# Will this change to a Trainium2 kernel pass its check?

The kernel runs 3 model parts in a row (swinl, fnetl, tinyllama) on the 8 cores of one Trainium2 chip. It is written with Tile and Bass and kept as a source tree under src/, which a build step joins into one file. The check builds it, runs it in the instruction-level simulator with the race detector on, and compares the outputs with a reference. The source before the change passes.

## The change

~~~diff
--- a/src/common/weights.py
+++ b/src/common/weights.py
@@ -12,6 +12,8 @@
     def view(self, net, lo, hi):
         full = net.ins[self.source][0 : self.tiles * P, self.block]
         return full.rearrange("(k p) n -> p k n" if self.major == "tile" else "(p k) n -> p k n", p=P)[:, lo:hi, :]
+    def clear(self, net):
+        net.nc.gpsimd.memset(net.tile(f"{self.name}.rest")[self.rest :, 0, :], 0.0)
     def load(self, net, i):
         if i == len(self.parts):
             tile = net.tile(f"{self.name}.rest")
@@ -25,6 +27,6 @@
         return [self.load(net, i) for i in range(len(self.parts) + bool(self.rest))]
     def at(self, net, k, cols=slice(None)):
         if k == self.tiles:
-            return net[f"{self.name}.rest"][0 : self.rest, 0, cols]
+            return net[f"{self.name}.rest"][:, 0, cols]
         return net[f"{self.name}.{k // self.step}"][:, k % self.step, cols]
 
--- a/src/fnetl/load.py
+++ b/src/fnetl/load.py
@@ -20,5 +20,8 @@
         transpose_blocks(nc, bank, [rows[:, m, j * P : (j + 1) * P] for m in range(c.IN_TILES)], net["ident"])
         crit, rest = by_owner(bank[:].rearrange("p m t -> p (m t)"))
         for dst, src in ((first[:, j, i, :, 0 : c.CRIT], crit), (first[:, j, i, :, c.CRIT :], rest)):
-            nc.vector.tensor_scalar(dst, src, -1.0 if i else 1.0, None, ALU.mult)
+            if j % 2:
+                nc.scalar.mul(dst, src, -1.0 if i else 1.0)
+            else:
+                nc.vector.tensor_scalar(dst, src, -1.0 if i else 1.0, None, ALU.mult)
 
--- a/src/fnetl/norm.py
+++ b/src/fnetl/norm.py
@@ -53,7 +53,7 @@
     for slot in range(-(-c.CRIT0 // 128)):
         lo = slot * 128
         k = min(128, c.CRIT0 - lo)
-        made.append(net.nc.sync.dma_start(out[lo : lo + k, :], rows[:k, slot, :]))
-    made.append(net.nc.sync.dma_start(out[c.CRIT0 :, :], net["f_rows_c"][: c.S - c.CRIT0, :]))
+        made.append(net.nc.scalar.dma_start(out[lo : lo + k, :], rows[:k, slot, :]))
+    made.append(net.nc.scalar.dma_start(out[c.CRIT0 :, :], net["f_rows_c"][: c.S - c.CRIT0, :]))
     after(net.tc, made[0], net.first["finish"], "rows of the FNet layer leave behind the last all-to-all")
 
--- a/src/fnetl/plan.py
+++ b/src/fnetl/plan.py
@@ -3,7 +3,7 @@
 def plan_fnetl(plan):
     add = plan.add
     for name in ("cos", "sin"):
-        add(f"f_{name}", [P, c.IN_TILES, c.S], BF, "s_attn", "s_down")
+        add(f"f_{name}", [P, c.IN_TILES, c.S], BF, "s_attn", "f_mix")
     add("f_first", [P, c.IN_TILES, 2, 8, c.OWN], BF, "s_up", "f_mix")
     c.CD.plan(plan, "s_attn", "f_mix")
     c.SD.plan(plan, "s_attn", "f_mix")
--- a/src/fnetl/run.py
+++ b/src/fnetl/run.py
@@ -3,25 +3,28 @@
 from src.common.filler import Filler, Warm, drive, warm
 from src.common.tables import preload
 from src.common.views import flat
-from src.fnetl import config as f_config, mix as f_mix, mlp as f_mlp, norm as f_norm
+from src.fnetl import config as f_config, load as f_load, mix as f_mix, mlp as f_mlp, norm as f_norm
 from src.swinl.run import send_rows
 from src.tinyllama import config as t_config, load as t_load, mlp as t_mlp
 def fnet(net, stream):
     ex, y = net.ex, net["s_y"]
     count = ex.turn("x", net["f_x"][:], y[:])
     ex.wait("x", count, net["f_x"][:])
-    warm(net, 14)
+    for i in range(2):
+        f_load.build_first(net, i)
+    warm(net, 8)
     f_mix.mix_tokens(net)
     count = ex.turn("pq", net["f_pq_in"][:], net["f_pq"][:])
     ex.wait("pq", count, net["f_pq_in"][:])
     warm(net, 10)
     z = f_mix.mix_features(net)
+    t_mlp.clear(net)
     stream.issue("down_0", t_load.load_down(net, t_config.BLOCKS[:2]), gate=net.first["features"])
     drive(f_norm.norm_a(net, z), Warm(net))
     for n in "cr":
         every, h = net[f"f_h_all_{n}"], net[f"f_h_{n}"]
         count = ex.gather("h" + n, flat(every), h[:].rearrange("p k t -> p (k t)"))
-        ex.wait("h" + n, count, every[:], block=n == "c")
+        ex.wait("h" + n, count, every[:])
     f_norm.residual(net)
     warm(net, 8)
     for steps in (f_mlp.up_steps(net, "c"), f_mlp.down_steps(net, "c")):
@@ -35,6 +38,10 @@
     drive(chain(norm, t_mlp.norm(net)), rest)
     count = ex.gather("tn", flat(net["t_xn"]), net["t_send"][:].rearrange("p k t -> p (k t)"))
     ex.wait("tn", count, net["t_xn"][:])
+    mine = net.tile("f_mine_c")[: f_config.CRIT, :]
+    f_norm.turn_out(net, "c", mine)
+    count = ex.gather_rows("tx", net["f_rows_c"][: 8 * f_config.CRIT, :], mine)
+    ex.wait("tx", count, net["f_rows_c"][:])
     rest.rest()
     preload(net, ACT.Silu)
     send_part(net, "r", block=True)
@@ -44,10 +51,6 @@
     count = ex.turn("f" + n, flat(net[f"f_got_{n}"]), flat(net[f"f_part_{n}"]))
     ex.wait("f" + n, count, net[f"f_got_{n}"][:], block=block)
 def hand_over(net):
-    ex, mine = net.ex, net.tile("f_mine_c")[: f_config.CRIT, :]
-    f_norm.turn_out(net, "c", mine)
-    count = ex.gather_rows("tx", net["f_rows_c"][: 8 * f_config.CRIT, :], mine)
-    ex.wait("tx", count, net["f_rows_c"][:])
     yield 0
     yield from f_norm.norm_b(net, "r")
     yield 0
--- a/src/swinl/run.py
+++ b/src/swinl/run.py
@@ -64,8 +64,6 @@
     s_mlp.up(net, 1)
     s_mlp.own(net, 0)
     last.turn(net)
-    for i in range(2):
-        f_load.build_first(net, i)
     net.nc.gpsimd.memset(net.tile("f_pq")[:], 0.0)
     s_mlp.up(net, 0)
     for n in range(2):
--- a/src/tinyllama/mlp.py
+++ b/src/tinyllama/mlp.py
@@ -14,12 +14,16 @@
     for k in range(c.KD):
         dst, src = h[:, k, :].rearrange("p (r t) -> p r t", r=8), every[:, :, k % c.IN_K, :]
         gain = net.vec.col(net, "tinyllama_g_m", k)
-        if k % 4 == 3:
+        if k in (2, 5, 8, 11, 13, 15):
             nc.scalar.mul(dst, src, gain)
         else:
             nc.vector.tensor_scalar(dst, src, gain, None, ALU.mult)
+def clear(net):
+    net.nc.gpsimd.memset(net.tile("t_hid")[c.H % 128 :, len(c.NT) - 1, :], 0.0)
+    for w in c.WD:
+        w.clear(net)
 def hidden(net):
-    nc, h, hid = net.nc, net["t_h"], net.tile("t_hid")
+    nc, h, hid = net.nc, net["t_h"], net["t_hid"]
     for i, (lo, n) in enumerate(c.NT):
         banks, gate = [], net.tile(f"t_gate{i % 2}")
         for w in (c.WG, c.WU):
@@ -32,7 +36,7 @@
 def down(net, s):
     nc, hid, part = net.nc, net["t_hid"], net.tile("t_part")
     bank, block, lo = net.banks.f32(c.OUT), c.WD[s * c.OUT // c.BLOCK], s * c.OUT % c.BLOCK
-    accumulate(nc, bank[: c.T, :], [(hid[:n, i, :], block.at(net, i, slice(lo, lo + c.OUT))) for i, (_, n) in enumerate(c.NT)])
+    accumulate(nc, bank[: c.T, :], [(hid[:, i, :], block.at(net, i, slice(lo, lo + c.OUT))) for i in range(len(c.NT))])
     (nc.vector.tensor_copy if s % 2 else nc.scalar.copy)(part[: c.T, s, :], bank[: c.T, :])
 def finish(net):
     nc, got, ident = net.nc, net["t_got"], net["ident"][: c.T, : c.T]
--- a/src/tinyllama/plan.py
+++ b/src/tinyllama/plan.py
@@ -10,7 +10,7 @@
     add("t_h", [P, c.KD, c.T], BF, "t_norm", "t_up")
     for i in range(2):
         add(f"t_gate{i}", [P, c.T], F32, "t_up", "t_up")
-    add("t_hid", [P, len(c.NT), c.T], BF, "t_up", "t_down")
+    add("t_hid", [P, len(c.NT), c.T], BF, "f_mix", "t_down")
     add("t_part", [P, 8, c.OUT], BF, "t_down", "t_down")
 def receive_tinyllama(plan, first):
     plan.add("t_xn", [P, 8, c.IN_K, c.OWN], BF, first, "t_up")
~~~

## Review

The diff moves t_hid to live from f_mix, lengthens the lives of f_cos and f_sin from s_down to f_mix, and reads all partitions of the last .rest and t_hid slices in down. Starting from the hunk in src/tinyllama/plan.py: which phases do the t_hid tile and its weight neighbours have?

~~~text
$ cat -n src/tinyllama/plan.py | sed -n '1,40p'
1	from src.common.base import BF, F32, P
2	from src.tinyllama import config as c
3	def plan_tinyllama(plan):
4	    add = plan.add
5	    c.WG.plan(plan, "s_proj", "t_up")
6	    c.WU.plan(plan, "s_up", "t_up")
7	    for w in c.WD:
8	        w.plan(plan, "f_mix", "t_down")
9	    add("t_send", [P, c.IN_K, c.OWN], BF, "f_end", "t_norm")
10	    add("t_h", [P, c.KD, c.T], BF, "t_norm", "t_up")
11	    for i in range(2):
12	        add(f"t_gate{i}", [P, c.T], F32, "t_up", "t_up")
13	    add("t_hid", [P, len(c.NT), c.T], BF, "t_up", "t_down")
14	    add("t_part", [P, 8, c.OUT], BF, "t_down", "t_down")
15	def receive_tinyllama(plan, first):
16	    plan.add("t_xn", [P, 8, c.IN_K, c.OWN], BF, first, "t_up")
17	    plan.add("t_got", [P, 8, c.OUT], BF, first, "t_end")
18	    plan.add("t_y_all", [P, 8, c.OUT], BF, first, "t_end")
19	    return ["t_xn", "t_got", "t_y_all"]
~~~

Lines 7-8 show that the WD weights live from f_mix to t_down; line 13 starts t_hid at t_up, which the diff changes to f_mix. These lines do not show the .rest tiles. The hunk in src/common/weights.py adds clear: how are .rest tiles sized and filled, and which rows does load write?

~~~text
$ cat -n src/common/weights.py | sed -n '1,40p'
1	from src.common.base import BF, P
2	class Weight:
3	    def __init__(self, name, source, tiles, cols, step, major="tile", rest=0, first=0):
4	        self.name, self.source, self.tiles, self.cols, self.step = name, source, tiles, cols, step
5	        self.major, self.rest, self.block = major, rest, slice(first, first + cols)
6	        self.parts = [(k, min(k + step, tiles)) for k in range(0, tiles, step)]
7	    def plan(self, plan, born, dies):
8	        for i, (lo, hi) in enumerate(self.parts):
9	            plan.add(f"{self.name}.{i}", [P, hi - lo, self.cols], BF, born, dies)
10	        if self.rest:
11	            plan.add(f"{self.name}.rest", [P, 1, self.cols], BF, born, dies)
12	    def view(self, net, lo, hi):
13	        full = net.ins[self.source][0 : self.tiles * P, self.block]
14	        return full.rearrange("(k p) n -> p k n" if self.major == "tile" else "(p k) n -> p k n", p=P)[:, lo:hi, :]
15	    def load(self, net, i):
16	        if i == len(self.parts):
17	            tile = net.tile(f"{self.name}.rest")
18	            return tile, tile[0 : self.rest, 0, :], net.ins[self.source][self.tiles * P :, self.block]
19	        lo, hi = self.parts[i]
20	        tile = net.tile(f"{self.name}.{i}")
21	        return tile, tile[:], self.view(net, lo, hi)
22	    def chunks(self, net):
23	        return [net[f"{self.name}.{i}"] for i in range(len(self.parts))]
24	    def loads(self, net):
25	        return [self.load(net, i) for i in range(len(self.parts) + bool(self.rest))]
26	    def at(self, net, k, cols=slice(None)):
27	        if k == self.tiles:
28	            return net[f"{self.name}.rest"][0 : self.rest, 0, cols]
29	        return net[f"{self.name}.{k // self.step}"][:, k % self.step, cols]
~~~

Lines 16-18 give rows 0 to rest - 1 of the .rest tile as the load's destination, and lines 10-11 plan the tile with all P partitions; both load and the new clear fetch it with net.tile. The hunk in src/tinyllama/mlp.py uses c.H, c.NT and c.WD: what are the value of rest, the partition start, and the shapes in src/tinyllama/config.py?

~~~text
$ cat -n src/tinyllama/config.py | sed -n '1,30p'
1	from src.common.base import ALL, CORES
2	from src.common.weights import Weight
3	T, D, HID = 96, 2048, 5632
4	OWN = T // CORES
5	KD = D // 128
6	IN_K = 8
7	H = HID // CORES
8	NT = [(i * 128, min(128, H - i * 128)) for i in range(-(-H // 128))]
9	OUT = D // CORES
10	EPS = 1e-06
11	SHARDS = {"tinyllama_w_gate": (None, ALL), "tinyllama_w_up": (None, ALL), "tinyllama_w_down": (ALL, None)}
12	VECTORS = [("tinyllama_g_m", D)]
13	WG = Weight("t_wg", "tinyllama_w_gate", KD, H, 4)
14	WU = Weight("t_wu", "tinyllama_w_up", KD, H, 4)
15	BLOCK = 512
16	WD = [Weight(f"t_wd{q}", "tinyllama_w_down", H // 128, BLOCK, H // 128, rest=H % 128, first=q * BLOCK) for q in range(D // BLOCK)]
17	SLOTS = [4, 5, 6, 7, 1, 2, 3, 0]
18	BLOCKS = list(dict.fromkeys(s * OUT // BLOCK for s in SLOTS))
~~~

The .rest rows are known, but not what repeated net.tile fetches mean. From net.tile, net[...], net.first and Stream.issue in the diff: where are the tile pool, its placement, the stream and the gather helpers defined in src/?

~~~text
$ grep -rnE 'def (tile|__getitem__|issue|gather|gather_rows|turn|wait|after|place|add|plan|first|drive|drain|first_|fit|receive_\w+)\b|t_hid|f_rows_c|"tx"|\bfirst\[' src
src/swinl/plan.py:39:def receive_swinl(plan, first):
src/swinl/attend.py:29:def turn(net, t, g):
src/schedule.py:19:EXCHANGES = ["att", "h2", "part0", "part1", "y", "x", "pq", "hc", "hr", "fc", "fr", "tn", "tx", "fy", "tp", "ty"]
src/common/filler.py:25:def drive(chain, filler):
src/common/arena.py:8:    def add(self, name, shape, dtype, born, dies, at=None):
src/common/arena.py:13:    def place(self):
src/common/arena.py:36:    def tile(self, name):
src/common/stream.py:7:    def issue(self, name, loads, gate=None, queue=None):
src/common/order.py:7:def after(tc, later, earlier, reason):
src/common/vectors.py:11:    def plan(self, plan, first, last):
src/common/vectors.py:26:    def turn(self, net):
src/common/vectors.py:46:    def plan(self, plan, first, last):
src/common/weights.py:7:    def plan(self, plan, born, dies):
src/common/exchange.py:14:    def gather(self, name, every, mine):
src/common/exchange.py:16:    def gather_rows(self, name, every, mine):
src/common/exchange.py:18:    def turn(self, name, got, sent):
src/common/exchange.py:20:    def wait(self, name, count, *buffers, block=False):
src/common/net.py:14:    def __getitem__(self, name):
src/common/net.py:16:    def tile(self, name):
src/tinyllama/mlp.py:22:    nc, h, hid = net.nc, net["t_h"], net.tile("t_hid")
src/tinyllama/mlp.py:33:    nc, hid, part = net.nc, net["t_hid"], net.tile("t_part")
src/tinyllama/mlp.py:43:    x = net["f_rows_c"][: c.T, ds((net.pid % 4) * c.OUT, c.OUT)]
src/tinyllama/mlp.py:44:    net.first["finish"] = nc.vector.tensor_tensor(net["t_y_all"][: c.T, 0, :], bank[: c.T, :], x, ALU.add)
src/tinyllama/plan.py:13:    add("t_hid", [P, len(c.NT), c.T], BF, "t_up", "t_down")
src/tinyllama/plan.py:15:def receive_tinyllama(plan, first):
src/build.py:181:    def place(name):
src/fnetl/mix.py:13:        accumulate(nc, bank[:], [(tiles[j], first[:, j, i]) for j in range(c.IN_TILES)])
src/fnetl/norm.py:24:    net.first["norm_" + n] = accumulate(net.nc, bank[:], [(net["ident"][:], got[:, r]) for r in range(8)])
src/fnetl/norm.py:57:    made.append(net.nc.sync.dma_start(out[c.CRIT0 :, :], net["f_rows_c"][: c.S - c.CRIT0, :]))
src/fnetl/norm.py:58:    after(net.tc, made[0], net.first["finish"], "rows of the FNet layer leave behind the last all-to-all")
src/fnetl/plan.py:29:def receive_fnetl(plan, first):
src/fnetl/plan.py:35:    plan.add("f_rows_c", [P, c.D], BF, first, "t_end")
src/fnetl/plan.py:37:    return ["f_x", "f_pq_in", "f_h_all_c", "f_h_all_r", "f_got_c", "f_got_r", "f_rows_c", "f_rows_r"]
src/fnetl/run.py:19:    stream.issue("down_0", t_load.load_down(net, t_config.BLOCKS[:2]), gate=net.first["features"])
src/fnetl/run.py:34:    stream.issue("down_1", t_load.load_down(net, t_config.BLOCKS[2:]), gate=net.first["norm_c"])
src/fnetl/run.py:49:    count = ex.gather_rows("tx", net["f_rows_c"][: 8 * f_config.CRIT, :], mine)
src/fnetl/run.py:50:    ex.wait("tx", count, net["f_rows_c"][:])
src/fnetl/load.py:22:        for dst, src in ((first[:, j, i, :, 0 : c.CRIT], crit), (first[:, j, i, :, c.CRIT :], rest)):
~~~

config.py lines 3-16 give H = 5632/8 = 704 and rest = 704 - 5*128 = 64, so the memsets start at partition 64. The grep pointed to src/common/exchange.py lines 14-20 for the gathers. How are semaphores chosen there for "tx", which the diff moves?

~~~text
$ cat -n src/common/exchange.py | sed -n '1,60p'
1	from concourse.replica_groups import get_cc_xor_peer_info
2	from src.common.base import CORES, ENG, GROUPS
3	class Exchange:
4	    def __init__(self, net, names, buffers):
5	        self.net, self.slot = net, {n: i for i, n in enumerate(names)}
6	        self.held = net.tc.collective(replica_groups=GROUPS, sems=len(names), shared_outs=[b[:] for b in buffers])
7	        self.cc = self.held.__enter__()
8	        self.gains = {}
9	        self.from_others = 3 * 16 + 4 * 8
10	    def close(self):
11	        self.held.__exit__(None, None, None)
12	    def sem(self, name):
13	        return self.cc.sems[self.slot[name]]
14	    def gather(self, name, every, mine):
15	        return self.cc.remote_dma_broadcast_einops(every, mine, remote_sem=self.sem(name), repeat="R p f -> S p R f")
16	    def gather_rows(self, name, every, mine):
17	        return self.cc.remote_dma_broadcast_einops(every, mine, remote_sem=self.sem(name), repeat="R p f -> S (R p) f")
18	    def turn(self, name, got, sent):
19	        return self.cc.remote_dma_broadcast_einops(got, sent, remote_sem=self.sem(name), rearrange="R P S F -> S P R F")
20	    def wait(self, name, count, *buffers, block=False):
21	        return self.cc.wait_inc(self.sem(name), count, acquire=list(buffers), block_collective=block)
22	    def send_pieces(self, name, pieces_of, to):
23	        gains = {}
24	        for arm in self.net.tc.SwitchCoreId([ENG.Pool], n=128):
25	            rank = arm.logical % CORES
26	            pieces = pieces_of(rank)
27	            if not pieces:
28	                continue
29	            target = to(rank) if callable(to) else to
30	            peer = get_cc_xor_peer_info(arm.logical, rank ^ target)
31	            for dst, src in pieces:
32	                self.cc.remote_dma(dst, src, remote_sem=self.sem(name), pid=peer.peer_pid,
33	                                   routing_id=peer.peer_routing_id, dma_engine_mask=peer.peer_dma_mask)
34	            gains[rank] = len(pieces) * peer.peer_dma_mask.bit_count()
35	        self.gains[name] = self.gains.get(name, 0) + sum(gains.values())
36	    def swap(self, name, dst, src, block=False):
37	        self.send_pieces(name, lambda r: [(dst, src)], lambda r: r ^ 1)
38	        return self.wait(name, 16, dst, block=block)
~~~

Lines 5-7 and 12-21 give each name its own semaphore, so "tx" moved does not share one with "tn"; what block does is not shown there. From the hunks in src/fnetl/run.py: what stands around clear, the removed block of "hc", build_first, and the "tx" gather?

~~~text
$ cat -n src/fnetl/run.py | sed -n '1,62p'
1	from itertools import chain
2	from src.common.base import ACT
3	from src.common.filler import Filler, Warm, drive, warm
4	from src.common.tables import preload
5	from src.common.views import flat
6	from src.fnetl import config as f_config, mix as f_mix, mlp as f_mlp, norm as f_norm
7	from src.swinl.run import send_rows
8	from src.tinyllama import config as t_config, load as t_load, mlp as t_mlp
9	def fnet(net, stream):
10	    ex, y = net.ex, net["s_y"]
11	    count = ex.turn("x", net["f_x"][:], y[:])
12	    ex.wait("x", count, net["f_x"][:])
13	    warm(net, 14)
14	    f_mix.mix_tokens(net)
15	    count = ex.turn("pq", net["f_pq_in"][:], net["f_pq"][:])
16	    ex.wait("pq", count, net["f_pq_in"][:])
17	    warm(net, 10)
18	    z = f_mix.mix_features(net)
19	    stream.issue("down_0", t_load.load_down(net, t_config.BLOCKS[:2]), gate=net.first["features"])
20	    drive(f_norm.norm_a(net, z), Warm(net))
21	    for n in "cr":
22	        every, h = net[f"f_h_all_{n}"], net[f"f_h_{n}"]
23	        count = ex.gather("h" + n, flat(every), h[:].rearrange("p k t -> p (k t)"))
24	        ex.wait("h" + n, count, every[:], block=n == "c")
25	    f_norm.residual(net)
26	    warm(net, 8)
27	    for steps in (f_mlp.up_steps(net, "c"), f_mlp.down_steps(net, "c")):
28	        Filler(steps).rest()
29	    send_part(net, "c")
30	    rest = Filler(chain(f_mlp.up_steps(net, "r"), f_mlp.down_steps(net, "r")))
31	    rest.run(24)
32	    norm = f_norm.norm_b(net, "c")
33	    rest.run(next(norm))
34	    stream.issue("down_1", t_load.load_down(net, t_config.BLOCKS[2:]), gate=net.first["norm_c"])
35	    drive(chain(norm, t_mlp.norm(net)), rest)
36	    count = ex.gather("tn", flat(net["t_xn"]), net["t_send"][:].rearrange("p k t -> p (k t)"))
37	    ex.wait("tn", count, net["t_xn"][:])
38	    rest.rest()
39	    preload(net, ACT.Silu)
40	    send_part(net, "r", block=True)
41	    send_rows(net)
42	def send_part(net, n, block=False):
43	    ex = net.ex
44	    count = ex.turn("f" + n, flat(net[f"f_got_{n}"]), flat(net[f"f_part_{n}"]))
45	    ex.wait("f" + n, count, net[f"f_got_{n}"][:], block=block)
46	def hand_over(net):
47	    ex, mine = net.ex, net.tile("f_mine_c")[: f_config.CRIT, :]
48	    f_norm.turn_out(net, "c", mine)
49	    count = ex.gather_rows("tx", net["f_rows_c"][: 8 * f_config.CRIT, :], mine)
50	    ex.wait("tx", count, net["f_rows_c"][:])
51	    yield 0
52	    yield from f_norm.norm_b(net, "r")
53	    yield 0
54	    f_norm.turn_out(net, "r", net["f_rows_r"][: f_config.REST, 0, :])
55	    f_norm.send_rows(net)
~~~

Against run.py lines 18-24 and 47-50, the diff puts clear ahead of the "down_0" issue and moves "tx" before rest.rest. Open hazards: early use of f_mine_c, late build_first inputs, a partial .rest or t_hid write, the unblocked "hc" wait, the scalar output queue. From the fnetl/plan.py hunk: when are f_mine_c, f_first, f_pq_in, f_got and f_rows_c live?

~~~text
$ cat -n src/fnetl/plan.py | sed -n '1,37p'
1	from src.common.base import BF, F32, P
2	from src.fnetl import config as c
3	def plan_fnetl(plan):
4	    add = plan.add
5	    for name in ("cos", "sin"):
6	        add(f"f_{name}", [P, c.IN_TILES, c.S], BF, "s_attn", "s_down")
7	    add("f_first", [P, c.IN_TILES, 2, 8, c.OWN], BF, "s_up", "f_mix")
8	    c.CD.plan(plan, "s_attn", "f_mix")
9	    c.SD.plan(plan, "s_attn", "f_mix")
10	    c.WU.plan(plan, "s_attn", "t_up")
11	    c.WD.plan(plan, "s_attn", "t_up")
12	    add("f_pq", [P, 8, c.PQ], BF, "s_up", "f_mix")
13	    add("f_x1", [P, c.KD, c.OWN], F32, "f_norm", "t_up")
14	    for n in ("a", "c", "r"):
15	        t = c.OWN if n == "a" else c.PARTS[n][1] - c.PARTS[n][0]
16	        add(f"f_zb_{n}", [P, c.KD, t], BF, "f_norm", "t_up")
17	        add(f"f_c_{n}", [P, c.KD, t], F32, "f_norm", "t_up")
18	        add(f"f_sq_{n}", [P, c.KD, t], BF, "f_norm", "t_up")
19	        add(f"f_small_{n}", [P, 8], F32, "f_norm", "t_up")
20	        add(f"f_mean_{n}", [P, t], F32, "f_norm", "t_up")
21	    for n, (lo, hi) in c.PARTS.items():
22	        t = hi - lo
23	        add(f"f_h_{n}", [P, c.KD, t], BF, "f_norm", "t_up")
24	        add(f"f_hid_{n}", [P, c.KH, 8 * t], BF, "f_up", "t_up")
25	        add(f"f_part_{n}", [P, 8, c.KD, t], BF, "f_down", "t_up")
26	        add(f"f_z2_{n}", [P, c.KD, t], F32, "f_end", "t_up")
27	        add(f"f_yT_{n}", [P, c.KD, t], BF, "f_end", "t_up")
28	    add("f_mine_c", [P, c.D], BF, "f_end", "t_up")
29	def receive_fnetl(plan, first):
30	    plan.add("f_x", [P, 8, P], BF, first, "f_mix")
31	    plan.add("f_pq_in", [P, 8, c.PQ], BF, first, "f_norm")
32	    for n, (lo, hi) in c.PARTS.items():
33	        plan.add(f"f_h_all_{n}", [P, 8, c.KD, hi - lo], BF, first, "t_up")
34	        plan.add(f"f_got_{n}", [P, 8, c.KD, hi - lo], BF, first, "t_up")
35	    plan.add("f_rows_c", [P, c.D], BF, first, "t_end")
36	    plan.add("f_rows_r", [P, 3, c.D], BF, first, "t_end")
37	    return ["f_x", "f_pq_in", "f_h_all_c", "f_h_all_r", "f_got_c", "f_got_r", "f_rows_c", "f_rows_r"]
~~~

Lines 7 and 28 show f_first reaching f_mix and f_mine_c living from f_end to t_up, so both moved uses are inside their planned lives if run in those phases. The grep pointed to src/common/arena.py lines 8-36: how are lives turned into addresses, and does a second Arena.tile make a new tile?

~~~text
$ cat -n src/common/arena.py | sed -n '1,60p'
1	from src.common.base import elems, size_of
2	SBUF_BYTES = 207 * 1024
3	ALIGN = 64
4	class Plan:
5	    def __init__(self, stages):
6	        self.order = {s: i for i, s in enumerate(stages)}
7	        self.entries = {}
8	    def add(self, name, shape, dtype, born, dies, at=None):
9	        assert name not in self.entries, name
10	        need = -(-elems(shape) * size_of(dtype) // ALIGN) * ALIGN
11	        self.entries[name] = dict(name=name, shape=shape, dtype=dtype, need=need,
12	                                  born=self.order[born], dies=self.order[dies], at=at)
13	    def place(self):
14	        placed = []
15	        todo = sorted(self.entries.values(), key=lambda e: (e["at"] is None, -(e["dies"] - e["born"]) * e["need"], e["name"]))
16	        for e in todo:
17	            busy = sorted((f["at"], f["at"] + f["need"]) for f in placed if f["born"] <= e["dies"] and e["born"] <= f["dies"])
18	            if e["at"] is None:
19	                at = 0
20	                for lo, hi in busy:
21	                    if at + e["need"] <= lo:
22	                        break
23	                    at = max(at, hi)
24	                e["at"] = at
25	            assert e["at"] + e["need"] <= SBUF_BYTES, f"{e['name']} does not fit: {e['at']} + {e['need']}"
26	            placed.append(e)
27	        return max(e["at"] + e["need"] for e in placed)
28	    def peak(self):
29	        return max(sum(e["need"] for e in self.entries.values() if e["born"] <= i <= e["dies"]) for i in self.order.values())
30	class Arena:
31	    def __init__(self, tc, plan):
32	        self.plan = plan
33	        self.top = plan.place()
34	        self.held = tc.tile_pool(name="arena", bufs=1)
35	        self.pool = self.held.__enter__()
36	    def tile(self, name):
37	        e = self.plan.entries[name]
38	        return self.pool.tile(list(e["shape"]), e["dtype"], name=name, tag=name, offset=e["at"])
39	    def close(self):
40	        self.held.__exit__(None, None, None)
~~~

Lines 17-24 give an entry without a preset address bytes that no already placed entry with an overlapping life holds, end stages included; line 38 asks the pool for a tile at each call of Arena.tile, at the planned offset and with the name as tag. The grep pointed to src/common/net.py lines 14-16: does net.tile cache, or does load after clear replace the tile that clear zeroed?

~~~text
$ cat -n src/common/net.py | sed -n '1,40p'
1	from src.common.arena import Arena
2	from src.common.banks import Banks
3	class Net:
4	    def __init__(self, tc, ins, outs, plan):
5	        self.tc, self.nc, self.ins, self.outs = tc, tc.nc, ins, outs
6	        self.arena = Arena(tc, plan)
7	        self.banks = Banks(tc)
8	        self.t = {}
9	        self.first = {}
10	    def read_core(self):
11	        self.pid = self.nc.partition_id()
12	        self.own = self.pid % 2
13	        self.peer = 1 - self.own
14	    def __getitem__(self, name):
15	        return self.t[name]
16	    def tile(self, name):
17	        if name not in self.t:
18	            self.t[name] = self.arena.tile(name)
19	        return self.t[name]
20	    def close(self):
21	        self.banks.close()
22	        self.arena.close()
~~~

Lines 16-19 cache by name, so clear and load share one .rest tile and clear and hidden share one t_hid tile. clear stands directly before stream.issue("down_0") in the diff; the grep pointed to src/common/stream.py line 7. How does issue order its DMAs?

~~~text
$ cat -n src/common/stream.py | sed -n '1,40p'
1	from src.common.order import after
2	RING = 16
3	class Stream:
4	    def __init__(self, net):
5	        self.net, self.turn = net, 0
6	        self.ring = [net.tc.alloc_semaphore(f"weights_{i}") for i in range(RING)]
7	    def issue(self, name, loads, gate=None, queue=None):
8	        tc, queue = self.net.tc, queue or self.net.nc.sync
9	        for lo in range(0, len(loads), RING):
10	            done = {}
11	            with tc.tile_critical(name=f"load_{name}_{lo}", done=done):
12	                section = tc.active_crit_inst
13	                for tile, dst, src in loads[lo : lo + RING]:
14	                    sem = self.ring[self.turn % RING]
15	                    self.turn += 1
16	                    queue.dma_start(dst, src).then_inc(sem, 16)
17	                    done[(sem, 16)] = [tile[:]]
18	            if gate is not None:
19	                after(tc, section, gate, f"stream batch {name} is gated")
~~~

Line 17 registers the whole tile, tile[:], under the semaphore of its load; line 8 defaults to the sync queue, which the FNet output DMAs leave in the diff. From hand_over and f_norm.send_rows: where does src/tinyllama/run.py drive hand_over relative to hidden, down and finish?

~~~text
$ cat -n src/tinyllama/run.py | sed -n '1,50p'
1	from itertools import chain
2	from src.common.filler import warm, weave
3	from src.fnetl import norm as f_norm
4	from src.fnetl.run import hand_over
5	from src.swinl import mlp as s_mlp
6	from src.tinyllama import config as t_config, mlp as t_mlp
7	def down_steps(net):
8	    t, got, part = t_config.T, net["t_got"], net.tile("t_part")
9	    for s in t_config.SLOTS:
10	        t_mlp.down(net, s)
11	        net.ex.send_pieces("tp", lambda r: [(got[:t, r, :], part[:t, s, :])] if r != s else [], s)
12	        yield 0
13	def llama(net):
14	    ex = net.ex
15	    t_mlp.apply_gain(net)
16	    weave(chain(t_mlp.hidden(net), down_steps(net)), hand_over(net))
17	    t, got, rows = t_config.T, net["t_got"], net["t_y_all"]
18	    ex.wait("tp", ex.from_others, got[:])
19	    warm(net, 6)
20	    t_mlp.finish(net)
21	    ex.send_pieces("ty", lambda r: [(rows[:t, r, :], rows[:t, 0, :])] if r else [], 0)
22	    with net.tc.If(net.pid == 0):
23	        ex.wait("y", ex.gains["y"], net["s_y_all"][:])
24	        s_mlp.store(net)
25	        ex.wait("fy", ex.gains["fy"], net["f_rows_r"][:])
26	        f_norm.store(net)
27	        ex.wait("ty", ex.gains["ty"], rows[:])
28	        t_mlp.store(net)
~~~

Lines 16-20 drive hand_over beside hidden and down, before finish; f_norm.store stays after finish at line 26. The diff puts turn_out between drive and rest.rest in src/fnetl/run.py, where the unfinished rest may hold a PSUM bank. Which banks do turn_out, norm_b and the f_mlp steps take, where do they yield, and what does build_first read?

~~~text
$ grep -rnE 'banks\.|yield|def (turn_out|up_steps|down_steps|norm_b|build_first)|rows = |rows, |first = |first, ' src/fnetl
src/fnetl/mix.py:9:    nc, x, first, pq = net.nc, net["f_x"], net["f_first"], slots(net["f_pq"])
src/fnetl/mix.py:12:        bank = net.banks.f32(8, c.OWN)
src/fnetl/mix.py:15:    bank = net.banks.bf16(c.IN_TILES, P)
src/fnetl/mix.py:22:    bank = net.banks.f32(c.KD, c.OWN)
src/fnetl/norm.py:11:    yield from center_steps(net, z[:], work, vec.cols(net, "fnetl_g_a0"), c.EPS, rstd)
src/fnetl/norm.py:23:    bank = net.banks.f32(c.KD, hi - lo)
src/fnetl/norm.py:26:def norm_b(net, n):
src/fnetl/norm.py:30:    yield from center_steps(net, z[:], work, vec.cols(net, "fnetl_g_b0"), c.EPS, rstd)
src/fnetl/norm.py:33:def turn_out(net, n, rows):
src/fnetl/norm.py:37:        bank = net.banks.bf16(half, 128)
src/fnetl/norm.py:44:        rows = min(t - at, 128 - p)
src/fnetl/norm.py:45:        out.append((at, rows, p, slot))
src/fnetl/norm.py:49:    rows = net["f_rows_r"]
src/fnetl/norm.py:52:    out, rows, made = net.outs[1], net["f_rows_r"], []
src/fnetl/mlp.py:3:def up_steps(net, n):
src/fnetl/mlp.py:6:        bank = net.banks.f32(8, hi - lo)
src/fnetl/mlp.py:10:                yield True
src/fnetl/mlp.py:13:        yield True
src/fnetl/mlp.py:14:def down_steps(net, n):
src/fnetl/mlp.py:18:        bank = net.banks.f32(each, 8, t)
src/fnetl/mlp.py:25:                    yield True
src/fnetl/mlp.py:28:        yield True
src/fnetl/plan.py:30:    plan.add("f_x", [P, 8, P], BF, first, "f_mix")
src/fnetl/plan.py:31:    plan.add("f_pq_in", [P, 8, c.PQ], BF, first, "f_norm")
src/fnetl/plan.py:33:        plan.add(f"f_h_all_{n}", [P, 8, c.KD, hi - lo], BF, first, "t_up")
src/fnetl/plan.py:34:        plan.add(f"f_got_{n}", [P, 8, c.KD, hi - lo], BF, first, "t_up")
src/fnetl/plan.py:35:    plan.add("f_rows_c", [P, c.D], BF, first, "t_end")
src/fnetl/plan.py:36:    plan.add("f_rows_r", [P, 3, c.D], BF, first, "t_end")
src/fnetl/run.py:51:    yield 0
src/fnetl/run.py:52:    yield from f_norm.norm_b(net, "r")
src/fnetl/run.py:53:    yield 0
src/fnetl/load.py:16:def build_first(net, i):
src/fnetl/load.py:17:    nc, rows, first = net.nc, net["f_sin" if i else "f_cos"], net.tile("f_first")
src/fnetl/load.py:19:        bank = net.banks.bf16(c.IN_TILES, P)
~~~

The grep shows that load.py:17 reads f_cos and f_sin, now kept to f_mix; turn_out takes banks inside a loop over halves, and the f_mlp steps yield with a bank open. The number of banks was not read, so that hazard stays open, as do the meaning of block and the total SBUF fit. Does the changed kernel pass its check?

## Verdict

1. down now reads all 128 partitions of the last t_hid and .rest slices. config.py:3-16 gives H = 704 and rest = 704 - 5*128 = 64, so clear zeroes partitions 64 to 127, while weights.py:18 loads 0 to 63. Previously the reads stopped at 64.
2. net.py:16-19 caches tiles by name, so clear and load share each .rest tile, and clear and hidden share t_hid. WD (plan.py:7-8) and the changed t_hid live from f_mix, and arena.py:17 separates lives inclusively. No shared bytes were found.
3. The heaviest risk is losing the memset's order against the weight DMA or the PE read. stream.py:17 registers tile[:] for each load, and the copied rows do not overlap the zeroed ones. Tile likely orders the reader behind both; its section code was not read.
4. build_first reads f_cos and f_sin (load.py:17), now kept to f_mix, and runs before mix_tokens. f_first spans s_up to f_mix.
5. "tx" has its own semaphore (exchange.py:5-13). f_mine_c starts at f_end, and norm is driven before turn_out.
6. Open: turn_out takes banks while rest may hold one (mlp.py:6-28). The bank count was not read; a few rotations likely fit.
7. The scalar output DMA follows finish (tinyllama/run.py:20-26), so no earlier ACT work likely waits behind it.
8. Open: removing block on "hc", and the SBUF fit of longer lives (arena.py:25). Separate semaphores and buffers make the former likely harmless.

Forecast: passes.

## The check

~~~text
tile_stack_swinl_fnetl_tinyllama.py: 40 modules, 1224 lines
Relative error of output 0 in the simulator: 4.279e-03
Relative error of output 1 in the simulator: 5.220e-03
Relative error of output 2 in the simulator: 6.718e-03
1 passed
~~~

## What the pass rests on

The check passed, and its three errors stay below 7e-03. Safety likely rests on the zeroed rows of the .rest and t_hid tiles, now read whole. Following weights.py clear and mlp.py clear from the diff: which lines of src/ write or read a .rest tile, t_hid, or call clear, so that no second writer of those rows remains?

~~~text
$ grep -rnE '\.rest\b|t_hid|clear\(|hid\[|memset' src
src/swinl/mlp.py:13:        return lambda bank: nc.scalar.activation(hid[:, n, :], bank[:], ACT.Gelu_apprx_tanh, bias=net.vec.col(net, "swinl_b_up", n))
src/swinl/run.py:17:    net.nc.gpsimd.memset(net.tile("t_got")[:], 0.0)
src/swinl/run.py:67:    net.nc.gpsimd.memset(net.tile("f_pq")[:], 0.0)
src/swinl/qkv.py:42:    nc.gpsimd.memset(v[:, t, :, c.HD : c.HD + 1], 1.0)
src/common/consts.py:15:    nc.vector.memset(net.tile("zeros")[:], 0.0)
src/common/consts.py:18:    nc.gpsimd.memset(flip[:], 0.0)
src/common/consts.py:21:    nc.gpsimd.memset(net.tile("ones_row")[:], 1.0)
src/common/consts.py:22:    nc.gpsimd.memset(net.tile("minus_half")[:], -0.5)
src/common/consts.py:23:    nc.gpsimd.memset(net.tile("mean_bf")[:], 1.0 / 1024)
src/common/weights.py:5:        self.major, self.rest, self.block = major, rest, slice(first, first + cols)
src/common/weights.py:10:        if self.rest:
src/common/weights.py:11:            plan.add(f"{self.name}.rest", [P, 1, self.cols], BF, born, dies)
src/common/weights.py:15:    def clear(self, net):
src/common/weights.py:16:        net.nc.gpsimd.memset(net.tile(f"{self.name}.rest")[self.rest :, 0, :], 0.0)
src/common/weights.py:19:            tile = net.tile(f"{self.name}.rest")
src/common/weights.py:20:            return tile, tile[0 : self.rest, 0, :], net.ins[self.source][self.tiles * P :, self.block]
src/common/weights.py:27:        return [self.load(net, i) for i in range(len(self.parts) + bool(self.rest))]
src/common/weights.py:30:            return net[f"{self.name}.rest"][:, 0, cols]
src/tinyllama/mlp.py:21:def clear(net):
src/tinyllama/mlp.py:22:    net.nc.gpsimd.memset(net.tile("t_hid")[c.H % 128 :, len(c.NT) - 1, :], 0.0)
src/tinyllama/mlp.py:24:        w.clear(net)
src/tinyllama/mlp.py:26:    nc, h, hid = net.nc, net["t_h"], net["t_hid"]
src/tinyllama/mlp.py:34:        nc.vector.tensor_tensor(hid[:n, i, :], gate[:n, :], banks[1], ALU.mult)
src/tinyllama/mlp.py:37:    nc, hid, part = net.nc, net["t_hid"], net.tile("t_part")
src/tinyllama/mlp.py:39:    accumulate(nc, bank[: c.T, :], [(hid[:, i, :], block.at(net, i, slice(lo, lo + c.OUT))) for i in range(len(c.NT))])
src/tinyllama/plan.py:13:    add("t_hid", [P, len(c.NT), c.T], BF, "f_mix", "t_down")
src/fnetl/mlp.py:11:        nc.scalar.activation(hid[:, j, :].rearrange("p (r t) -> p r t", r=8), bank[:], ACT.Gelu_apprx_tanh,
src/fnetl/mlp.py:23:                nc.tensor.matmul(out, c.WD.at(net, j, slice((m + i) * P, (m + i + 1) * P)), hid[:, j, :], start=j == 0, stop=j == c.KH - 1)
src/fnetl/run.py:21:    t_mlp.clear(net)
src/fnetl/run.py:31:        Filler(steps).rest()
src/fnetl/run.py:45:    rest.rest()
~~~

The complete grep shows one memset of a .rest tile, weights.py line 16, one load of partitions 0 to 63, lines 19-20, and one matmul operand that spans all partitions of the tile, line 30. What does the check report when line 16 keeps the tile but no longer zeroes partitions 64 to 127?

In src/common/weights.py line 16 zeroes partitions 64 to 127 of each WD .rest tile. The load on lines 19-20 writes partitions 0 to 63 alone, and down now reads all 128 through line 30. Without the memset the matmul takes bytes that nothing wrote through this tensor: unwritten SBUF or the remains of a former tenant. The zero rows kept in t_hid do not excuse that, because the check looks at the read itself and zero times a NaN is NaN. The kernel should stop with a bad read in down.

~~~diff
--- a/src/common/weights.py
+++ b/src/common/weights.py
@@ -13,7 +13,7 @@
         full = net.ins[self.source][0 : self.tiles * P, self.block]
         return full.rearrange("(k p) n -> p k n" if self.major == "tile" else "(p k) n -> p k n", p=P)[:, lo:hi, :]
     def clear(self, net):
-        net.nc.gpsimd.memset(net.tile(f"{self.name}.rest")[self.rest :, 0, :], 0.0)
+        net.tile(f"{self.name}.rest")
     def load(self, net, i):
         if i == len(self.parts):
             tile = net.tile(f"{self.name}.rest")
~~~

The build should succeed, and the simulator should stop on a bad read: the matmul of down in src/tinyllama/mlp.py reads partitions 64 to 127 of a t_wd .rest tile, likely reported as uninitialized or potentially conflicting.

~~~text
tile_stack_swinl_fnetl_tinyllama.py: 40 modules, 1224 lines
E   concourse.bass_interp.WorkerFailure: Worker process crashed during simulation: 1 (exit code 1), 2 (exit code 1), 3 (exit code 1), 4 (exit code 1), 5 (exit code 1), 6 (exit code 1), 7 (exit code 1), 8 (exit code 1)
E   Worker 1 raised RuntimeError: Attempt to read data for sbuf tensor t_wd2.rest_1800 (id: 107) accessed memory that's potentially conflicting with
E     - s_wd.0_162 (debug: Some(OpDebugInfo(OpDebugInfoData { op_name: None, tensorizer_id: None, filename: Some("tile_stack_swinl_fnetl_tinyllama.py"), lineno: Some(60), bass_funcname: Some("common_arena__Arena.tile"), kernel_name: Some("test_tile_stack_swinl_fnetl_tinyllama:timed_kernel"), 
E    [len(self.mem_ids) = 144]
E   caused by RuntimeError: in instruction I-2704: OpDebugInfo(OpDebugInfoData { op_name: None, tensorizer_id: None, filename: Some("tile_stack_swinl_fnetl_tinyllama.py"), lineno: Some(597), bass_funcname: Some("common_matmul__accumulate"), kernel_name: Some("test_tile_stack_swinl_fnetl_tinyllama:timed_kernel"), 
E   (The other workers' errors are in this exception's `raised`, and on stderr.)
1 failed
~~~

## Why

The change widens the last operands of down to all 128 partitions. In src/common/weights.py the load still writes only partitions 0 to 63 of each WD .rest tile, and clear zeroes partitions 64 to 127 through the same cached tile. The changed kernel passed. With that memset alone removed, the run failed: worker 1 reported a read of t_wd2.rest potentially conflicting with s_wd.0, raised in common_matmul__accumulate. The runs do not isolate the t_hid memset, the longer lives of f_cos, f_sin and t_hid, the earlier "tx" gather, the unblocked "hc" wait or the scalar output queue. In these runs, down held where every partition it read of a .rest tile had been written through that tile, by load or by clear, and failed where partitions 64 to 127 had not.

Read before the verdict: src/tinyllama/plan.py:1-40, src/common/weights.py:1-40, src/tinyllama/config.py:1-30, src/common/exchange.py:1-60, src/fnetl/run.py:1-62, src/fnetl/plan.py:1-37, src/common/arena.py:1-60, src/common/net.py:1-40, src/common/stream.py:1-40, src/tinyllama/run.py:1-50.
